# Will this change to a Trainium2 kernel pass its check?

The kernel runs 3 model parts in a row (internvit, dcn, santa) on the 8 cores of one Trainium2 chip. It is written with Tile and Bass and kept as a source tree under src/, which a build step joins into one file. The check builds it, runs it in the instruction-level simulator with the race detector on, and compares the outputs with a reference. The source before the change passes.

## The change

~~~diff
--- a/src/results.py
+++ b/src/results.py
@@ -30,12 +30,11 @@
     return [(rows, rows.turn(env, env.banks.ring(rows.name), src)) for rows, src in ((Y0[1], env.sb["iv_yT1"]), (Y1, env.sb["dcn_y1"]))]
 def send(env, rows):
     env.exchange.send_to_zero(rows.slots(env), env.sb[rows.name][:], env.sb[f"{rows.name}_own"][:])
-def send_y0_and_y1(env, turned):
-    for rows, ps in turned:
-        for out, part in rows.pieces(ps, env.sb[f"{rows.name}_own"]):
-            copied = env.nc.scalar.copy(out, part)
-        env.order.mark(rows.name, copied)
-        send(env, rows)
+def send_turned(env, rows, ps):
+    for out, part in rows.pieces(ps, env.sb[f"{rows.name}_own"]):
+        copied = env.nc.scalar.copy(out, part)
+    env.order.mark(rows.name, copied)
+    send(env, rows)
 def store_y0_and_y1(env):
     store(env, (Y0[1], env.outs[0], CUTS[1]), (Y1, env.outs[1], CUTS[0]))
 def clear_y2(env):
--- a/src/santa/flow.py
+++ b/src/santa/flow.py
@@ -13,9 +13,11 @@
     results.clear_y2(env)
     warm.keep(env, env.banks.ids("sa_warm")[0], 10, sb["sa_wup_0"][:, 0, 0:512])
     mlp.up(env, env.banks.ids("sa_up"), range(1))
-    results.send_y0_and_y1(env, turned)
+    results.send_turned(env, *turned[0])
     env.stream.enter("dcn_deep3", "dcn_join", "sa_norm", "sa_up", "sa_down", depth=8, behind="y0_1")
-    mlp.up(env, env.banks.ids("sa_up"), range(1, 8))
+    mlp.up(env, env.banks.ids("sa_up"), range(1, 5))
+    results.send_turned(env, *turned[1])
+    mlp.up(env, env.banks.ids("sa_up"), range(5, 8))
     for half in (0, 1):
         mlp.down(env, half, env.banks.ids("sa_down"))
         env.exchange.scatter(sb[f"sa_recv{half}"][:], sb[f"sa_part{half}"][:].rearrange("p s n t -> p s (n t)"))
~~~

## Review

The change splits send_y0_and_y1 so that the second send comes after up-projection steps 1 to 4 and after the stream entry behind y0_1. What does src/results.py set for rows, turned pieces, marks and sends?

~~~text
$ cat -n src/results.py | sed -n '1,80p'
1	from src.common.kinds import ENG
2	from src.common.routes import arms
3	from src.common.rows import Rows
4	from src.common.tokens import CUTS
5	from src.dcn import rest
6	from src.internvit import finish
7	from src.santa.config import OTHERS
8	Y0 = (Rows("y0_0", 64, 1024, 2), Rows("y0_1", 64, 1024, 2))
9	Y1, Y2 = Rows("y1", 64, 2048, 2), (Rows("y2_0", 24, 1024, 4), Rows("y2_1", 24, 1024, 4))
10	LANDED = (Y0[1], Y1, *Y2)
11	def buffers():
12	    out = [Y0[0].landing("dcn_deep2", "dcn_deep3")]
13	    for rows in LANDED:
14	        out += [rows.landing("sa_norm", "sa_finish"), rows.own("sa_norm", "sa_finish")]
15	    return out
16	def store(env, *jobs):
17	    for _, rank in arms(env.tc, (ENG.SP,)):
18	        for rows, out, cuts in jobs if rank == 0 else ():
19	            rows.store(env, out, cuts)
20	def first_half_of_y0(env):
21	    ring, slots = env.banks.ring("y0_0"), Y0[0].slots(env)
22	    for rank, slot in enumerate(slots):
23	        for out, ps in Y0[0].pieces(Y0[0].turn(env, ring, env.sb["dcn_xT"][:, rank]), slot):
24	            env.nc.vector.tensor_copy(out, ps)
25	    store(env, (Y0[0], env.outs[0], CUTS[0]))
26	def turn_rows(env, columns, deep):
27	    finish.total(env, 1, env.banks.ring("y0_1"))
28	    for others in OTHERS:
29	        rest.join(env, columns, deep, others)
30	    return [(rows, rows.turn(env, env.banks.ring(rows.name), src)) for rows, src in ((Y0[1], env.sb["iv_yT1"]), (Y1, env.sb["dcn_y1"]))]
31	def send(env, rows):
32	    env.exchange.send_to_zero(rows.slots(env), env.sb[rows.name][:], env.sb[f"{rows.name}_own"][:])
33	def send_y0_and_y1(env, turned):
34	    for rows, ps in turned:
35	        for out, part in rows.pieces(ps, env.sb[f"{rows.name}_own"]):
36	            copied = env.nc.scalar.copy(out, part)
37	        env.order.mark(rows.name, copied)
38	        send(env, rows)
39	def store_y0_and_y1(env):
40	    store(env, (Y0[1], env.outs[0], CUTS[1]), (Y1, env.outs[1], CUTS[0]))
41	def clear_y2(env):
42	    for rows in Y2:
43	        env.nc.gpsimd.memset(env.sb[f"{rows.name}_own"][:], 0.0)
44	def send_y2(env, half):
45	    rows = Y2[half]
46	    ps = rows.turn(env, env.banks.ring("y2"), env.sb[f"sa_yT{half}"])
47	    for i, (out, part) in enumerate(rows.pieces(ps, env.sb[f"{rows.name}_own"])):
48	        if i % 2:
49	            env.nc.scalar.copy(out, part)
50	        else:
51	            env.nc.vector.tensor_copy(out, part)
52	    send(env, rows)
53	def store_y2(env):
54	    store(env, *((rows, env.outs[2][:, 1024 * i : 1024 * i + 1024], [(0, 24, 0)]) for i, rows in enumerate(Y2)))
~~~

It showed that turn_rows takes PSUM rings for y0_1 and y1, scalar copies drain them, and order.mark precedes each of their two sends. The same lines named env.banks.ring, env.order.mark and env.exchange.send_to_zero as what the moved code depends on. Where over the whole of src are y0_1, y1, the sa_up banks and the marks named?

~~~text
$ grep -rnE 'y0_1|"y1|sa_up|order\.|behind' src
src/internvit/proj.py:24:            env.order.mark(f"proj{half}", first)
src/internvit/front.py:59:        22: [first.project, lambda: env.stream.enter("iv_attend0", depth=8, behind="proj0")],
src/internvit/plan.py:14:    "y0_1": (7,),
src/internvit/back.py:10:    env.stream.enter("iv_attend0", "iv_proj0", "iv_proj1", "iv_up0", depth=4, behind="proj1")
src/internvit/back.py:14:    env.stream.enter("iv_down0", depth=4, behind="proj1")
src/schedule.py:24:STAGES += ["sa_norm", "sa_up", "sa_down", "sa_finish"]
src/dcn/first.py:19:        env.order.mark(weight, first)
src/dcn/flow.py:14:    env.stream.enter("iv_up1", "iv_finish0", "iv_down1", "dcn_first", "dcn_deep2", depth=8, behind="dcn_wd2")
src/dcn/flow.py:16:    env.stream.enter("dcn_cross1", depth=8, behind="dcn_wc1")
src/dcn/plan.py:3:BANKS = {"dcn": (0, 1, 2, 3, 4, 5), "dcn_small": (6, 7), "y1": (3,)}
src/dcn/rest.py:12:        env.order.mark(weight, first)
src/common/stream.py:29:    def enter(self, *stages, depth=1, behind=None):
src/common/stream.py:34:            self.issue(now, depth, behind, f"stream_{stages[-1]}")
src/common/stream.py:35:    def issue(self, loads, depth, behind, name):
src/common/stream.py:38:            if behind:
src/common/stream.py:39:                self.env.order.hold(section, behind)
src/common/order.py:9:        self.tc.add_manual_dep(inst, self.marks[name].name, SYNC, reason=f"held behind {name}")
src/results.py:8:Y0 = (Rows("y0_0", 64, 1024, 2), Rows("y0_1", 64, 1024, 2))
src/results.py:9:Y1, Y2 = Rows("y1", 64, 2048, 2), (Rows("y2_0", 24, 1024, 4), Rows("y2_1", 24, 1024, 4))
src/results.py:27:    finish.total(env, 1, env.banks.ring("y0_1"))
src/results.py:37:        env.order.mark(rows.name, copied)
src/santa/flow.py:15:    mlp.up(env, env.banks.ids("sa_up"), range(1))
src/santa/flow.py:17:    env.stream.enter("dcn_deep3", "dcn_join", "sa_norm", "sa_up", "sa_down", depth=8, behind="y0_1")
src/santa/flow.py:18:    mlp.up(env, env.banks.ids("sa_up"), range(1, 8))
src/santa/mlp.py:12:    env.pipeline.run(f"sa_up_{parts[0]}", groups, banks, [sb[f"sa_wup_{c}"][:] for c in range(CHUNKS)] + [hall[:]], [env.vectors.page("santa_b_up")])
src/santa/plan.py:3:BANKS = {"sa_warm": (5, 3), "sa_up": (0, 1, 2, 4, 5), "sa_down": (0, 1, 2, 3, 4, 5), "sa_small": (6, 7), "sa_total": (6, 7), "y2": (4, 5)}
src/santa/plan.py:5:    out = [Buf(f"sa_hid_{m}", [128, 192], BF16, "sa_up", "sa_down") for m in range(8)]
src/santa/plan.py:17:        Buf("sa_hall", [128, 8, 16, 24], BF16, "dcn_deep2", "sa_up"),
src/santa/weights.py:4:        Weight("sa_wup", ins["santa_w_up"], "sa_up", "sa_up", early="dcn_deep2"),
src/build.py:187:        order.append(name)
~~~

The plans give y1 bank 3, y0_1 bank 7, and sa_up banks 0, 1, 2, 4 and 5; the stream is held behind mark y0_1. How does src/santa/mlp.py name and group its steps, given that line 12 uses parts[0]?

~~~text
$ cat -n src/santa/mlp.py | sed -n '1,50p'
1	from src.common import evac
2	from src.common.pipeline import Group
3	from src.santa.config import CHUNKS, OWN
4	ALL = slice(None)
5	def up(env, banks, parts):
6	    nc, sb = env.nc, env.sb
7	    groups, hall = [], sb["sa_hall"]
8	    for m in parts:
9	        pairs = [(env.stream.chunk("sa_wup", c)[:, m * 128 : (m + 1) * 128], hall[:, :, c, :]) for c in range(CHUNKS)]
10	        out, bias = sb[f"sa_hid_{m}"][:], env.vectors.col("santa_b_up", m)
11	        groups.append(Group([128, 8 * OWN], [(ALL, pairs)], "act", lambda ps, out=out, bias=bias: evac.gelu(env, out, ps, bias), out))
12	    env.pipeline.run(f"sa_up_{parts[0]}", groups, banks, [sb[f"sa_wup_{c}"][:] for c in range(CHUNKS)] + [hall[:]], [env.vectors.page("santa_b_up")])
13	def down(env, half, banks):
14	    nc, sb = env.nc, env.sb
15	    groups, part = [], sb[f"sa_part{half}"]
16	    hid = [sb[f"sa_hid_{k}"][:] for k in range(8)]
17	    for n in range(0, CHUNKS // 2, 2):
18	        parts = []
19	        for u in (0, 1):
20	            at = (half * CHUNKS // 2 + n + u) * 128
21	            parts.append(((ALL, u), [(env.stream.chunk("sa_wdown", k)[:, at : at + 128], hid[k]) for k in range(8)]))
22	        engine, out = "act" if n % 4 else "dve", part[:, :, n : n + 2, :].rearrange("p s u t -> p u s t")
23	        def empty(ps, engine=engine, out=out):
24	            return evac.copy(nc, engine, out, ps.rearrange("p u (s t) -> p u s t", t=OWN))
25	        groups.append(Group([128, 2, 8 * OWN], parts, engine, empty, part[:]))
26	    env.pipeline.run(f"sa_down{half}", groups, banks, [sb[f"sa_wdown_{k}"][:] for k in range(8)] + hid)
~~~

The plans also put sa_down on banks 0 to 5, which includes bank 3 of y1. The split makes two pipelines named sa_up_1 and sa_up_5. What does src/common/stream.py issue at enter, and what does the hold gate?

~~~text
$ cat -n src/common/stream.py | sed -n '1,60p'
1	from collections import Counter
2	from src.common.arena import Buf
3	from src.common.kinds import BF16
4	RING = 8
5	class Weight:
6	    def __init__(self, name, w, need, last, per=1, early="load"):
7	        self.name, self.w, self.per = name, w, per
8	        self.k, self.n = w.shape
9	        self.early, self.need, self.last = early, need, last
10	    def buffers(self):
11	        shape = [128, self.per, self.n]
12	        return [Buf(f"{self.name}_{i}", shape, BF16, None, self.last, self.need, self.early) for i in range(self.k // 128 // self.per)]
13	    def loads(self):
14	        rows = 128 * self.per
15	        for i in range(self.k // rows):
16	            yield f"{self.name}_{i}", self.w[i * rows : (i + 1) * rows, :].rearrange("(c p) n -> p c n", p=128)
17	class Stream:
18	    def __init__(self, env):
19	        self.env = env
20	        self.sems = [env.tc.alloc_semaphore(f"stream{i}") for i in range(RING)]
21	        self.turn = 0
22	        self.waiting, self.per = [], {}
23	    def add(self, first, weights):
24	        self.per = {w.name: w.per for w in weights}
25	        self.waiting = first + [load for w in weights for load in w.loads()]
26	    def chunk(self, name, c):
27	        per = self.per[name]
28	        return self.env.sb[f"{name}_{c // per}"][:, c % per, :]
29	    def enter(self, *stages, depth=1, behind=None):
30	        born = self.env.sb.plan.born
31	        now = [(self.env.sb[name][:], src) for name, src in self.waiting if born[name] in stages]
32	        self.waiting = [(name, src) for name, src in self.waiting if born[name] not in stages]
33	        if now:
34	            self.issue(now, depth, behind, f"stream_{stages[-1]}")
35	    def issue(self, loads, depth, behind, name):
36	        nc, counts, flying, done = self.env.nc, Counter(), [], {}
37	        with self.env.tc.tile_critical(name=name, done=done) as section:
38	            if behind:
39	                self.env.order.hold(section, behind)
40	            for out, src in loads:
41	                if len(flying) >= depth:
42	                    nc.sync.wait_ge(*flying[-depth])
43	                sem = self.sems[self.turn % RING]
44	                self.turn += 1
45	                counts[sem.num] += 16
46	                flying.append((sem, counts[sem.num]))
47	                nc.sync.dma_start(out=out, in_=src).then_inc(sem, 16)
48	                done[flying[-1]] = [out]
~~~

What do mark and hold in src/common/order.py set between the marked copy and the held section?

~~~text
$ cat -n src/common/order.py | sed -n '1,20p'
1	from concourse import mybir
2	SYNC = mybir.DependencyInfo(mybir.DependencyClass.Sync, mybir.DependencyReason.DATA)
3	class Order:
4	    def __init__(self, tc):
5	        self.tc, self.marks = tc, {}
6	    def mark(self, name, inst):
7	        self.marks[name] = inst.ins
8	    def hold(self, inst, name):
9	        self.tc.add_manual_dep(inst, self.marks[name].name, SYNC, reason=f"held behind {name}")
~~~

Stream.issue counts from zero within each critical section, and hold needs only the y0_1 mark, which the new order still sets earlier. How does src/common/pipeline.py count its semaphores per run and use banks when sa_up runs three times?

~~~text
$ cat -n src/common/pipeline.py | sed -n '1,80p'
1	class Group:
2	    def __init__(self, shape, parts, engine, evacuate, out):
3	        self.shape, self.parts, self.engine, self.evacuate, self.out = shape, parts, engine, evacuate, out
4	class Pipeline:
5	    def __init__(self, env):
6	        self.env = env
7	        self.made = env.tc.alloc_semaphore("groups_made")
8	        self.empty = {e: env.tc.alloc_semaphore(f"groups_emptied_{e}") for e in ("act", "dve")}
9	    def run(self, name, groups, banks, reads, act_reads=()):
10	        nc, made, empty, done = self.env.nc, self.made, self.empty, {}
11	        engines = {"act": nc.scalar, "dve": nc.vector}
12	        counts, last = {"act": 0, "dve": 0}, []
13	        tiles = [self.env.banks.take(b, groups[0].shape) for b in banks[: len(groups)]]
14	        with self.env.tc.tile_critical(name=name, done=done):
15	            for i, g in enumerate(groups):
16	                ps = tiles[i % len(tiles)]
17	                if i >= len(tiles):
18	                    nc.tensor.wait_ge(*last[i - len(tiles)])
19	                for n, (view, pairs) in enumerate(g.parts):
20	                    for j, (lhsT, rhs) in enumerate(pairs):
21	                        mm = nc.tensor.matmul(ps[view], lhsT, rhs, start=j == 0, stop=j == len(pairs) - 1)
22	                mm.then_inc(made, 1)
23	                engines[g.engine].wait_ge(made, i + 1)
24	                counts[g.engine] += 1
25	                g.evacuate(ps[:]).then_inc(empty[g.engine], 1)
26	                last.append((empty[g.engine], counts[g.engine]))
27	                done.setdefault(last[-1], []).append(g.out)
28	            done.setdefault((made, len(groups)), []).extend(reads)
29	            for i, t in enumerate(tiles):
30	                done[last[range(i, len(groups), len(tiles))[-1]]].append(t[:])
31	            done.get((empty["act"], counts["act"]), []).extend(act_reads)
~~~

Pipeline.run counts its semaphores from zero per section. Do the SBUF placements of src/common/arena.py, from which stream.py imports Buf, depend on the order of emission or only on stage names?

~~~text
$ cat -n src/common/arena.py | sed -n '1,75p'
1	import random
2	from src.common.kinds import size_of
3	ALIGN = 64
4	SMALL = 2048
5	PROLOGUE = 2
6	LIMIT = 207 * 1024
7	class Buf:
8	    def __init__(self, name, shape, dtype, first, last, need=None, early=None):
9	        self.name, self.shape, self.dtype, self.first, self.last = name, list(shape), dtype, first, last
10	        self.need, self.early = need, early
11	    def bytes(self):
12	        n = size_of(self.dtype)
13	        for d in self.shape[1:]:
14	            n *= d
15	        return -(-n // ALIGN) * ALIGN
16	class Plan:
17	    def __init__(self, bufs, stages, seed):
18	        self.at = {s: i for i, s in enumerate(stages)}
19	        self.stages = stages
20	        self.placed, self.offset, self.born = [], {}, {}
21	        fixed = [b for b in bufs if b.first is not None]
22	        random.Random(seed).shuffle(fixed)
23	        fixed.sort(key=lambda b: (self.at[b.last] < PROLOGUE, -b.bytes()))
24	        fits = all(self.put(b, self.at[b.first]) for b in fixed)
25	        born, self.lateness = 0, 0 if fits else float("inf")
26	        for b in bufs if fits else ():
27	            if b.first is None:
28	                tries = range(max(born, self.at[b.early]), self.at[b.need] + 1)
29	                born = next((s for s in tries if self.put(b, s)), len(stages))
30	                self.lateness += born * b.bytes() if born < len(stages) else float("inf")
31	    def put(self, b, born):
32	        last, n = self.at[b.last], b.bytes()
33	        assert born <= last, b.name
34	        busy = sorted((o, o + m) for o, m, lo, hi in self.placed if lo <= last and born <= hi)
35	        gaps, end = [], 0
36	        for o, e in busy + [(LIMIT, LIMIT)]:
37	            if o - end >= n:
38	                gaps.append((end, o))
39	            end = max(end, e)
40	        if not gaps:
41	            return False
42	        spot = gaps[-1][1] - n if n < SMALL and b.first is not None else gaps[0][0]
43	        self.placed.append((spot, n, born, last))
44	        self.offset[b.name], self.born[b.name] = spot, self.stages[born]
45	        return True
46	def best_plan(bufs, stages, tries=200):
47	    plan = min((Plan(bufs, stages, seed) for seed in range(tries)), key=lambda p: p.lateness)
48	    assert plan.lateness < float("inf"), "arena: no plan fits"
49	    return plan
50	class Arena:
51	    def __init__(self, pool, stages, bufs):
52	        self.pool = pool
53	        self.bufs = {b.name: b for b in bufs}
54	        assert len(self.bufs) == len(bufs), "two buffers of one name"
55	        self.plan = best_plan(bufs, stages)
56	        self.tiles = {}
57	    def __getitem__(self, name):
58	        if name not in self.tiles:
59	            b = self.bufs[name]
60	            self.tiles[name] = self.pool.tile(b.shape, b.dtype, name=name, tag=name, offset=self.plan.offset[name])
61	        return self.tiles[name]
~~~

Arena offsets depend on stage names and tiles are created at first use. Which stage order and environment does src/schedule.py pass?

~~~text
$ cat -n src/schedule.py | sed -n '1,80p'
1	from contextlib import ExitStack
2	from src import results
3	from src.common import consts, vectors
4	from src.common.arena import Arena
5	from src.common.banks import Banks
6	from src.common.env import Env
7	from src.common.kinds import ENG, PSUM
8	from src.common.tables import LN_EXP
9	from src.dcn import config as dcn_config
10	from src.dcn import first as dcn_first
11	from src.dcn import flow as dcn_flow
12	from src.dcn import plan as dcn_plan
13	from src.dcn import weights as dcn_weights
14	from src.internvit import back, front, qkv
15	from src.internvit import config as iv_config
16	from src.internvit import plan as iv_plan
17	from src.internvit import weights as iv_weights
18	from src.santa import config as sa_config
19	from src.santa import flow as sa_flow
20	from src.santa import plan as sa_plan
21	from src.santa import weights as sa_weights
22	STAGES = ["load", "iv_norm", "iv_attend0", "iv_proj0", "iv_proj1", "iv_up0", "iv_down0"]
23	STAGES += ["iv_up1", "iv_finish0", "iv_down1", "dcn_first", "dcn_deep2", "dcn_cross1", "dcn_deep3", "dcn_join"]
24	STAGES += ["sa_norm", "sa_up", "sa_down", "sa_finish"]
25	def run(tc, ins, outs):
26	    with ExitStack() as stack:
27	        pool = stack.enter_context(tc.tile_pool(name="arena", bufs=1))
28	        psum = stack.enter_context(tc.tile_pool(name="banks", bufs=1, space=PSUM))
29	        weights = iv_weights.weights(ins) + dcn_weights.weights(ins) + sa_weights.weights(ins)
30	        bufs = consts.buffers(STAGES[0], STAGES[-1]) + vectors.buffers(STAGES[0], STAGES[-1])
31	        bufs += iv_plan.buffers() + dcn_plan.buffers() + sa_plan.buffers() + results.buffers()
32	        bufs += [b for w in weights for b in w.buffers()]
33	        env = Env(tc, ins, outs, Arena(pool, STAGES, bufs), Banks(psum, iv_plan.BANKS, dcn_plan.BANKS, sa_plan.BANKS))
34	        env.stream.add(iv_weights.first_loads(ins), weights)
35	        stack.enter_context(tc.manual_schedule(engines={ENG.PE, ENG.Activation, ENG.DVE, ENG.Pool}))
36	        setup(env)
37	        layers(env)
38	def setup(env):
39	    env.tables.use(LN_EXP)
40	    env.stream.enter("load", depth=8)
41	    iv_weights.early_columns(env)
42	    qkv.prepare(env)
43	    for page, prefix, names in (
44	        (0, "internvit", iv_config.VECTORS),
45	        (0, "dcn", dcn_config.VECTORS),
46	        (1, "dcn", dcn_config.MORE_VECTORS),
47	        (1, "santa", sa_config.VECTORS),
48	    ):
49	        for v in names:
50	            env.vectors.load(page, f"{prefix}_{v}", env.ins[f"{prefix}_{v}"][:], env.nc.gpsimd)
51	    iv_weights.own_rows(env)
52	    env.stream.enter("iv_norm", depth=8)
53	def layers(env):
54	    sb, meet = env.sb, env.exchange.open
55	    units = front.keys_and_values(env)
56	    with meet([sb[n][:] for n in ("iv_mixr0", "iv_mixr1", "iv_h2all0")], 3, "first"):
57	        folds = [lambda: dcn_first.fold(env, "dcn_wd1"), lambda: dcn_first.fold(env, "dcn_wc0"), lambda: dcn_first.bias_plus_one(env)]
58	        front.attention(env, units, folds)
59	    with meet([sb[n][:] for n in ("iv_h2all1", "iv_recv0")], 2, "second"):
60	        back.first_half(env)
61	    with meet([sb[n][:] for n in ("dcn_xT", "dcn_hid1r", "dcn_x1r")], 3, "third"):
62	        back.second_half(env)
63	        dcn_flow.columns(env)
64	    with meet([sb[n][:] for n in ("sa_hall", "iv_recv1")], 2, "fourth"):
65	        back.send_part(env, 1)
66	        columns, deep = dcn_flow.tokens(env)
67	        sa_flow.tokens(env, columns, deep)
68	    with meet([sb[n][:] for n in ("sa_recv0", "sa_recv1", *(rows.name for rows in results.LANDED))], 6, "fifth"):
69	        sa_flow.perceptron(env, columns, deep)
~~~

schedule.py opens collective fifth with y1 in its landing list and six transfers, and makes PE, Activation, DVE and Pool run in written order. sa_up_1 takes banks 0, 1, 2, 4 while sa_up_5 takes 0, 1, 2: does the next section restart groups_emptied_act before the bank 4 gelu, count 4 on that semaphore, lands? What do docs say of tile_critical, its semaphores and done?

~~~text
$ grep -rnE 'tile_critical|critical section|alloc_semaphore|done=' docs
(library or docs, not printed)
~~~

docs/trainium-docs/programming-models/02-tile.md was pointed to at lines 118 to 173 for done sections. Which conditions must a done list meet when sections share semaphores, and what is checked or refused?

~~~text
$ cat -n docs/trainium-docs/programming-models/02-tile.md | sed -n '116,176p'
(library or docs, not printed)
~~~

The Tile page answered the count question for sections with done=: the count of a semaphore in the list runs on from section to section for as long as the context is open, and this core's increments are held back until the count of the section before is complete (those from other cores are not held). The kernel has to see to it that the body adds exactly its largest listed value on every path, and Tile stops the compile where it can count that it does not; sa_up_1 and sa_up_5 meet this. Lifetimes decide whether weights entered before y1_own is created can share its bytes. What need and last stages do the lines of src/santa/weights.py give?

~~~text
$ cat -n src/santa/weights.py | sed -n '1,15p'
1	from src.common.stream import Weight
2	def weights(ins):
3	    return [
4	        Weight("sa_wup", ins["santa_w_up"], "sa_up", "sa_up", early="dcn_deep2"),
5	        Weight("sa_wdown", ins["santa_w_down"], "sa_down", "sa_down", early="dcn_cross1"),
6	    ]
~~~

sa_wdown stays live to sa_down, so y1_own cannot share its bytes. Does the changed kernel pass the check?

## Verdict

1. The y1 copy and send move behind stream.enter and sa_up steps 1 to 4. The seven-step section becomes sa_up_1 (four groups) and sa_up_5 (three).
2. PSUM: y1 waits in bank 3 (dcn/plan.py 3). pipeline.py 13 gives the two runs banks 0, 1, 2, 4 and 0, 1, 2; sa_down takes bank 3 after the copy in text. Closed.
3. Counts: sa_up_5 reuses banks 0 to 2, so no bank wait of sa_up_5 covers the fourth gelu of sa_up_1. The Tile page says that, with done=, the count of a listed semaphore goes on from section to section until the context closes, and that this core's increments are held back until the section before has completed its count; pipeline.py 28 to 30 lists the true largest values. Closed.
4. SBUF: y1_own is now created after the loads. It lives sa_norm to sa_finish (results.py 14); sa_wup and sa_wdown last to sa_up and sa_down, sa_hid lives sa_up to sa_down, so arena.py 34 keeps them apart. The landing y1 is still created when collective fifth opens (schedule.py 68).
5. Order: the hold needs the y0_1 mark, still set first. Sa_up_0 already reads each sa_wup chunk, so steps 1 to 4 do not need the held loads: no cycle.
6. Still open: other weights that enter with this stream were not listed; likely harmless. The heaviest risk, step 3, comes out safe.

Forecast: passes.

## The check

~~~text
tile_stack_internvit_dcn_santa.py: 49 modules, 1333 lines
Relative error of output 0 in the simulator: 3.241e-03
Relative error of output 1 in the simulator: 5.237e-03
Relative error of output 2 in the simulator: 5.907e-03
1 passed
~~~

## What the pass rests on

The check passed, with one test passed and small relative errors. Safety looks to rest on y1 holding bank 3, outside the sa_up banks, until the later copy. What do the Tile docs say of a new tile at the place of a tile that is read later?

~~~text
$ grep -rnE 'tile slot|offset=|stale|after (its|the) release|released (tile|before)|last use|same tag' docs/trainium-docs/programming-models/02-tile.md
(library or docs, not printed)
~~~

Line 48 of 02-tile.md says that Tile holds back the first write of a tile placed with offset= until the tiles written before it on the same bytes are no longer used; by line 65, auto_bufs ignores offset=. What do the neighbouring lines say of an old tile used after that write in traced order?

~~~text
$ cat -n docs/trainium-docs/programming-models/02-tile.md | sed -n '46,98p'
(library or docs, not printed)
~~~

The same lines do not settle which message an old tile's later read brings. Which lines of docs speak of a deadlock at the build or a read of a tile after its slot was taken?

~~~text
$ grep -rnE 'waiting for tile slot|deadlocked|potentially conflicting|use.after|release_inst' docs
(library or docs, not printed)
~~~

The earlier searches showed bank 3 for y1 at line 3 of src/dcn/plan.py. Is that line unique in its file, so that the bank of y1 alone can be changed there?

~~~text
$ cat -n src/dcn/plan.py | sed -n '1,40p'
1	from src.common.arena import Buf
2	from src.common.kinds import BF16, F32
3	BANKS = {"dcn": (0, 1, 2, 3, 4, 5), "dcn_small": (6, 7), "y1": (3,)}
4	def buffers():
5	    return [
6	        Buf("dcn_bc0p1", [128, 2], F32, "load", "dcn_first"),
7	        Buf("dcn_xT", [128, 8, 8, 64], BF16, "iv_up1", "dcn_deep2"),
8	        Buf("dcn_own", [128, 2, 8, 64], BF16, "dcn_first", "dcn_first"),
9	        Buf("dcn_hid1", [128, 8, 128], BF16, "dcn_first", "dcn_deep3"),
10	        Buf("dcn_hid1r", [128, 8, 128], BF16, "iv_up1", "dcn_deep2"),
11	        Buf("dcn_x1", [128, 8, 128], BF16, "dcn_first", "dcn_deep3"),
12	        Buf("dcn_x1r", [128, 8, 128], BF16, "iv_up1", "dcn_cross1"),
13	        Buf("dcn_hid2", [128, 8, 64], BF16, "dcn_deep2", "dcn_deep3"),
14	        Buf("dcn_x2", [128, 16, 64], BF16, "dcn_cross1", "dcn_join"),
15	        Buf("dcn_c", [128, 16, 64], BF16, "dcn_cross1", "sa_norm"),
16	        Buf("dcn_t", [128, 16, 64], F32, "dcn_join", "sa_norm"),
17	        Buf("dcn_sq", [128, 16, 64], BF16, "dcn_cross1", "dcn_join"),
18	        Buf("dcn_inv", [128, 2, 64], F32, "dcn_cross1", "sa_norm"),
19	        Buf("dcn_y1", [128, 16, 64], BF16, "dcn_join", "sa_finish"),
20	    ]
~~~

src/dcn/plan.py line 3 gives y1 bank 3 in a line that stands once, and by line 48 of 02-tile.md the first write of a tile placed with offset= is held back until the tiles written before it on the same bytes are no longer used. Does y1 on bank 4, which sa_up_1 takes, stop the kernel?

Bank 3 guards the turned y1 rows: sa_up_1 and sa_up_5 take banks 0, 1, 2, 4 and 0, 1, 2, so none of their tiles meets the y1 tile before its copy. With y1 on bank 4, the fourth matmul group of sa_up_1 must wait for the last use of the y1 tile. That use is the scalar copy, which the written order of the Activation engine puts behind the gelu of that same group. Each waits on the other, so Tile's scheduler should likely report a deadlock at the build.

~~~diff
--- a/src/dcn/plan.py
+++ b/src/dcn/plan.py
@@ -1,6 +1,6 @@
 from src.common.arena import Buf
 from src.common.kinds import BF16, F32
-BANKS = {"dcn": (0, 1, 2, 3, 4, 5), "dcn_small": (6, 7), "y1": (3,)}
+BANKS = {"dcn": (0, 1, 2, 3, 4, 5), "dcn_small": (6, 7), "y1": (4,)}
 def buffers():
     return [
         Buf("dcn_bc0p1", [128, 2], F32, "load", "dcn_first"),
~~~

Deadlock at the build: Tile's scheduler likely refuses the kernel, naming a bank4 tile of section sa_up_1 that waits for the release of the y1 tile, before any core runs.

~~~text
tile_stack_internvit_dcn_santa.py: 49 modules, 1333 lines
E   concourse.bass_interp.DeadlockException: Deadlock detected!
E   Tile bank4_145_3424 (needed by I-6717, InstRemoteWaitInc from src/common/pipeline.py:14) is waiting for a slot of tag 'bank4' of pool 'banks' (bufs=1); all of that tag's slots are held by bank4_139_2767.
E   If the tiles on a line above must be live at the same time, raise bufs= for their tag or give some of them another tag.
E   If tiles on the same bytes must be live at the same time, give one of them other bytes, for example with offset= or a larger ring window.
Core 0 deadlocked waiting for tile slot bank4_145_3424 (space=PSUM, bytes=262144, tag=Some("bank4_banks_98")) in I-6717
(cores stuck: [0]; every core's waits and its program are in check.log)
1 failed
~~~

## Why

The turned y1 rows sit in PSUM bank 3 (src/dcn/plan.py line 3) until their scalar copy, which the change writes after sa_up_1. By src/common/pipeline.py line 13, sa_up_1 takes banks 0, 1, 2 and 4, so it leaves bank 3 alone. With y1 alone moved to bank 4, the build deadlocked: bank4_145_3424 waited for the slot held by bank4_139_2767. The message names neither y1 nor sa_up_1; that the holder is the y1 tile is inferred from the one changed line. The Activation order as the other half of the cycle is likely, but no run isolates it, the semaphore counts or the SBUF placement.

In these runs the kernel held while nothing taken between the turn of y1 and its copy used y1's bank, and failed when sa_up_1 took that bank in between.

Read before the verdict: src/results.py:1-80, src/santa/mlp.py:1-50, src/common/stream.py:1-60, src/common/order.py:1-20, src/common/pipeline.py:1-80, src/common/arena.py:1-75, src/schedule.py:1-80, docs/trainium-docs/programming-models/02-tile.md:116-176, src/santa/weights.py:1-15.
